# Will this change to a Trainium2 kernel pass its check?

The kernel runs 3 model parts in a row (amd135, samvit, qwen05) on the 8 cores of one Trainium2 chip. It is written with Tile and Bass and kept as a source tree under src/, which a build step joins into one file. The check builds it, runs it in the instruction-level simulator with the race detector on, and compares the outputs with a reference. The source before the change passes.

## The change

~~~diff
--- a/src/amd135/attention.py
+++ b/src/amd135/attention.py
@@ -6,7 +6,7 @@
 from src.common.matmul import accumulate
 from src.common.order import copy_on
 from src.common.routes import PAIR
-BY_ACT = (1, 2, 4, 7, 10)
+BY_ACT = (1, 2, 4, 5, 7, 10)
 BLOCKS = (3, 2, 1, 0)
 SLOTS = (2, 1, 0)
 UNITS = [(j, slot) for j in BLOCKS for slot in SLOTS]
--- a/src/samvit/ffn.py
+++ b/src/samvit/ffn.py
@@ -11,7 +11,7 @@
         self.hT, self.hidT = [a["s.n2.hT"], a["s.other.hT"]], [a[f"s.hid{i}T"] for i in range(2)]
         self.pre, self.hid = ([a[f"s.{n}{i}"] for i in range(2)] for n in ("pre", "hid"))
         self.there, self.back = a["s.there"], a["s.back"]
-        self.ps, self.halves = {}, [0, 0]
+        self.ps, self.sums, self.out = {}, {}, 0
     def do(self, pieces):
         for p in pieces.split():
             getattr(self, p[0])(int(p[1:]))
@@ -46,15 +46,18 @@
         ps, hidT = env.arena.banks("s.ps_down", 7 - i // 2, [P, hi - lo], F32), self.hidT[who]
         w = [env.stream.get(f"s.w_down{g}") for g in range(GROUPS)]
         accumulate(env, ps[:], [(hidT[:, c, :], w[c // BLOCKS][:, c % BLOCKS, lo:hi]) for c in range(hidT.shape[1])])
-        self.halves[who] += 1
-        if who == OTHER:
-            env.dve.tensor_copy(out=self.there[:, lo:hi], in_=ps[:])
-            if self.halves[who] == 2:
-                ffn.share(self.talk, "y", self.there[:], self.back[:])
+        self.sums[i] = ps
+        if len(self.sums) == 4:
+            env.stream.free(*(f"s.w_down{g}" for g in range(GROUPS)))
+    def C(self, i):
+        cols = slice(*column_groups(D)[i % 2])
+        if i < 2:
+            self.env.dve.tensor_copy(out=self.there[:, cols], in_=self.sums[i][:])
+            self.out += 1
         else:
-            env.residual.add(ps[:], slice(lo, hi))
-        if sum(self.halves) == 4:
-            env.stream.free(*(f"s.w_down{g}" for g in range(GROUPS)))
+            self.env.residual.add(self.sums[i][:], cols)
+        if i < 2 and self.out == 2:
+            ffn.share(self.talk, "y", self.there[:], self.back[:])
     def end(self, y, cols):
         env = self.env
         env.dve.tensor_tensor(out=y[:, cols], in0=self.back[:, cols], in1=env.arena["x"][:, cols], op=ALU.add)
--- a/src/schedule.py
+++ b/src/schedule.py
@@ -32,7 +32,7 @@
 from src.samvit.ffn import Ffn
 STAGES = ["setup", *amd_plan.STAGES, *sam_plan.STAGES, *qwen_plan.STAGES]
 LIMIT = 206 * 1024
-FILL = dict(norm="P5", products="A4 F3 A5 F4 D1", turned="F5", scores="D0")
+FILL = dict(norm="A4 P5", products="A5 F3", turn="F4", turned="F5", scores="D1", part1="C1", gather="D0 C0")
 BY_HAND = {ENG.PE, ENG.Activation, ENG.DVE, ENG.SP, ENG.Pool}
 def prepare(env, sbuf, psum):
     bufs = [Buf("x", (P, D), F32, "setup", "q.merge"), *consts.buffers(STAGES[-1]), *root.buffers("setup", STAGES[-1])]
@@ -127,7 +127,7 @@
         env.stream.hold(a["q.all"][:, 0, :].bitcast(BF16))
         handover.store(env, a["a.y"][:], a["a.yall"], env.outs[0])
         for i, (lo, hi) in enumerate(column_groups(SAM_D)):
-            ffn.do(f"D{2 + i}")
+            ffn.do(f"D{2 + i} C{2 + i}")
             ffn.end(a["s.y"], slice(lo, hi))
             handover.rows_to_root(talk, f"y1.{i}", a["s.y"][:, lo:hi], a[f"s.yall{i}"])
         qwen_ffn.run(env)
~~~

## Review

Nothing has been printed yet except the change itself, which moves the feed-forward pieces of samvit into other fill slots and splits the down product from its copy out. What do the pieces of src/samvit/ffn.py allocate, read and free, and in which PSUM banks do they write?

~~~text
$ cat -n src/samvit/ffn.py | sed -n '1,75p'
1	from src.common import ffn, norm
2	from src.common.env import ACT, ALU, BF16, F32, P
3	from src.common.ffn import OTHER, OWN
4	from src.common.matmul import HALF, accumulate, column_groups
5	from src.samvit.config import D, EPS, GROUPS
6	ORDER = ((OWN, 0), (OWN, 1), (OTHER, 0), (OTHER, 1), (OTHER, 2), (OWN, 2))
7	BLOCKS = HALF // P
8	class Ffn:
9	    def __init__(self, env, talk):
10	        self.env, self.talk, a = env, talk, env.arena
11	        self.hT, self.hidT = [a["s.n2.hT"], a["s.other.hT"]], [a[f"s.hid{i}T"] for i in range(2)]
12	        self.pre, self.hid = ([a[f"s.{n}{i}"] for i in range(2)] for n in ("pre", "hid"))
13	        self.there, self.back = a["s.there"], a["s.back"]
14	        self.ps, self.halves = {}, [0, 0]
15	    def do(self, pieces):
16	        for p in pieces.split():
17	            getattr(self, p[0])(int(p[1:]))
18	    def norm(self):
19	        env, col = self.env, lambda n: lambda c: self.env.columns["s"].col(n, c)
20	        norm.ln_features(env, "s.n2", env.arena["x"], col("g_m"), col("b_m"), EPS, (4, 5))
21	    def share(self):
22	        env, x = self.env, self.env.arena["x"]
23	        ffn.share(self.talk, "hT", self.hT[OWN][:], self.hT[OTHER][:])
24	        env.pool.tensor_tensor(out=x[:], in0=x[:], in1=env.arena["s.b_down"][:], op=ALU.add)
25	    def P(self, k):
26	        who, g = ORDER[k]
27	        w, ps = self.env.stream.get(f"s.w_up{g}"), self.env.arena.banks("s.psU", 6 + k % 2, [P, HALF], F32)
28	        accumulate(self.env, ps[:], [(self.hT[who][:, c, :], w[:, c, :]) for c in range(w.shape[1])])
29	        self.ps[k] = ps
30	        if k == len(ORDER) - 1:
31	            self.env.stream.free(*(f"s.w_up{i}" for i in range(GROUPS)))
32	    def A(self, k):
33	        g, pre = ORDER[k][1], self.pre[k % 2]
34	        bias = self.env.arena["s.b_up"][:, g * HALF : (g + 1) * HALF]
35	        self.env.dve.tensor_tensor(out=pre[:], in0=self.ps[k][:], in1=bias, op=ALU.add)
36	        self.env.act.activation(self.hid[k % 2][:], pre[:], ACT.Gelu_apprx_tanh)
37	    def F(self, k):
38	        who, g = ORDER[k]
39	        ps = self.env.arena.banks("s.psH", 5, [P, BLOCKS, P], BF16)
40	        for b in range(BLOCKS):
41	            self.env.pe.transpose(ps[:, b, :], self.hid[k % 2][:, b * P : (b + 1) * P], self.env.consts.ident[:])
42	        self.env.act.copy(self.hidT[who][:, g * BLOCKS : (g + 1) * BLOCKS, :], ps[:])
43	    def D(self, i):
44	        env, who = self.env, (OTHER, OWN)[i // 2]
45	        lo, hi = column_groups(D)[i % 2]
46	        ps, hidT = env.arena.banks("s.ps_down", 7 - i // 2, [P, hi - lo], F32), self.hidT[who]
47	        w = [env.stream.get(f"s.w_down{g}") for g in range(GROUPS)]
48	        accumulate(env, ps[:], [(hidT[:, c, :], w[c // BLOCKS][:, c % BLOCKS, lo:hi]) for c in range(hidT.shape[1])])
49	        self.halves[who] += 1
50	        if who == OTHER:
51	            env.dve.tensor_copy(out=self.there[:, lo:hi], in_=ps[:])
52	            if self.halves[who] == 2:
53	                ffn.share(self.talk, "y", self.there[:], self.back[:])
54	        else:
55	            env.residual.add(ps[:], slice(lo, hi))
56	        if sum(self.halves) == 4:
57	            env.stream.free(*(f"s.w_down{g}" for g in range(GROUPS)))
58	    def end(self, y, cols):
59	        env = self.env
60	        env.dve.tensor_tensor(out=y[:, cols], in0=self.back[:, cols], in1=env.arena["x"][:, cols], op=ALU.add)
~~~

src/samvit/ffn.py uses bank 6 + k % 2 for P, bank 5 for F and 7 - i // 2 for D; pre and hid alternate by k. In which places and in what order does src/schedule.py run the FILL pieces, and what is declared around them?

~~~text
$ cat -n src/schedule.py | sed -n '1,75p'
1	from src import windows
2	from src.amd135 import attention as amd_attention
3	from src.amd135 import ffn as amd_ffn
4	from src.amd135 import merge as amd_merge
5	from src.amd135 import plan as amd_plan
6	from src.amd135 import qkv as amd_qkv
7	from src.amd135 import setup as amd_setup
8	from src.amd135.config import D, LAYERS
9	from src.common import consts, handover, root
10	from src.common.arena import Arena, Buf
11	from src.common.env import BF16, ENG, F32, P
12	from src.common.exchange import Exchange
13	from src.common.flow import Flow
14	from src.common.matmul import column_groups
15	from src.common.residual import Residual
16	from src.common.stream import Stream
17	from src.qwen05 import attention as qwen_attention
18	from src.qwen05 import ffn as qwen_ffn
19	from src.qwen05 import inputs as qwen_inputs
20	from src.qwen05 import merge as qwen_merge
21	from src.qwen05 import output as qwen_output
22	from src.qwen05 import plan as qwen_plan
23	from src.qwen05 import qkv as qwen_qkv
24	from src.qwen05 import setup as qwen_setup
25	from src.samvit import attention as sam_attention
26	from src.samvit import merge as sam_merge
27	from src.samvit import plan as sam_plan
28	from src.samvit import qkv as sam_qkv
29	from src.samvit import setup as sam_setup
30	from src.samvit.config import D as SAM_D
31	from src.samvit.early import Early
32	from src.samvit.ffn import Ffn
33	STAGES = ["setup", *amd_plan.STAGES, *sam_plan.STAGES, *qwen_plan.STAGES]
34	LIMIT = 206 * 1024
35	FILL = dict(norm="P5", products="A4 F3 A5 F4 D1", turned="F5", scores="D0")
36	BY_HAND = {ENG.PE, ENG.Activation, ENG.DVE, ENG.SP, ENG.Pool}
37	def prepare(env, sbuf, psum):
38	    bufs = [Buf("x", (P, D), F32, "setup", "q.merge"), *consts.buffers(STAGES[-1]), *root.buffers("setup", STAGES[-1])]
39	    bufs += [*amd_plan.buffers(), *sam_plan.buffers(), *qwen_plan.buffers()]
40	    env.arena = a = Arena(sbuf, psum, bufs, STAGES, LIMIT)
41	    env.stream = Stream(env, a.top, LIMIT - a.top)
42	    env.exchange = Exchange(env)
43	    env.flow = Flow(env, "flow")
44	def run(env):
45	    a = env.arena
46	    env.consts = consts.Consts(env)
47	    for i in range(2):
48	        env.sp.dma_start(out=a[f"a0.x{i}"][:], in_=env.ins["amd135_x"][i * P : (i + 1) * P, :])
49	    amd_setup.inputs(env)
50	    amd, sam, qwen = windows.plan(env)
51	    env.stream.open(amd[0]["first"][:1])
52	    amd_setup.later_inputs(env)
53	    env.stream.open(amd[0]["first"][1:])
54	    env.consts.parity(env)
55	    amd_qkv.warm(env, 10)
56	    env.columns["a"].turn(5)
57	    env.rank_on_sp = env.sp.partition_id()
58	    amd_setup.own_rows(env)
59	    sam_setup.own_columns(env)
60	    env.residual = Residual(env, a["x"])
61	    env.residual.restart(a["a0.xb"][:])
62	    amd_layer(env, 0, amd[0], a["a1.xb"], first_extras)
63	    amd_layer(env, 1, amd[1], a["a.y"], second_extras)
64	    sam_and_qwen(env, sam, qwen)
65	def first_extras(env, stage):
66	    if stage == "sends":
67	        sam_setup.flips(env)
68	        amd_setup.masks(env)
69	    elif stage == "arrivals":
70	        sam_setup.position_bias(env)
71	        amd_setup.tables(env, "own")
72	        env.residual.settle()
73	    elif stage == "attention":
74	        sam_setup.inputs(env)
75	    elif stage == "hidden":
~~~

The question on src/schedule.py is still open after line 75. What do lines 76 to 150 of the same file run before, between and after the feed-forward pieces?

~~~text
$ cat -n src/schedule.py | sed -n '76,150p'
76	        sam_setup.repeat_rows(env)
77	def second_extras(env, stage):
78	    if stage == "arrivals":
79	        env.columns["s"].turn(5)
80	        env.columns["e"].turn(5)
81	    elif stage == "attention":
82	        qwen_setup.inputs(env)
83	def amd_layer(env, l, window, out, extras):
84	    partner = ("n1T", "nst1") if l else ()
85	    targets = [env.arena[f"a{l}.{n}"] for n in (*partner, "v", "qT", "kT", "mixed", "h1T", "fst1", "back")]
86	    with env.exchange.open(targets, (*(("n", "nst") if l else ()), "k", "v", "q", "mix", "hT", "st", "y")) as talk:
87	        values = amd_qkv.run(env, l, talk, lambda: extras(env, "sends"))
88	        extras(env, "arrivals")
89	        env.stream.hold(values[:, 0, :])
90	        env.stream.open(window["attention"])
91	        extras(env, "attention")
92	        amd_attention.run(env, l, talk)
93	        amd_merge.run(env, l, window["merge"])
94	        amd_ffn.run(env, l, talk, out, window["hidden"], lambda: extras(env, "hidden"))
95	def sam_and_qwen(env, sam, qwen):
96	    a = env.arena
97	    names = ("s.kT1", "s.v1", "s.other.hT", "s.back", "a.yall", "s.yall0", "s.yall1", "e.rows", "e.res", "e.parts", "q.all", "q.parts")
98	    sends = ("k", "v", "hT", "y", "y0", "rows", "res", "eparts", "y1.0", "y1.1", "all", "parts")
99	    with env.exchange.open([a[n] for n in names], sends) as talk:
100	        sam_qkv.run(env, talk, a["a.y"], sam["start"], lambda: qwen_setup.turn_cache(env))
101	        env.stream.hold(a["s.v1"][:, :P])
102	        env.stream.open(sam["attention"])
103	        sam_merge.add_bias(env)
104	        sam_attention.run(env)
105	        handover.rows_to_root(talk, "y0", a["a.y"][:], a["a.yall"])
106	        sam_merge.run(env, sam["merge"])
107	        ffn, early = Ffn(env, talk), Early(env, talk)
108	        early.pick_residual()
109	        ffn.norm()
110	        early.give_rows(a["s.n2.hT"][:])
111	        ffn.share()
112	        early.give_residual()
113	        env.stream.open(sam["early"], thin=True)
114	        ffn.do("P0 A0 P1")
115	        early.up()
116	        ffn.do("F0 A1")
117	        early.down()
118	        ffn.do("P2 F1 A2 P3 F2 A3 P4")
119	        talk.arrive_at_root([handover.rows_at_root(a["a.yall"], "y0")])
120	        early.arrive(qwen_inputs.residual(env))
121	        fill = lambda slot: ffn.do(FILL.get(slot, ""))
122	        first = qwen_qkv.run(env, fill)
123	        env.stream.open(qwen["input"], first)
124	        env.stream.open(qwen["later"])
125	        qwen_attention.run(env, fill)
126	        qwen_merge.run(env, talk, fill)
127	        env.stream.hold(a["q.all"][:, 0, :].bitcast(BF16))
128	        handover.store(env, a["a.y"][:], a["a.yall"], env.outs[0])
129	        for i, (lo, hi) in enumerate(column_groups(SAM_D)):
130	            ffn.do(f"D{2 + i}")
131	            ffn.end(a["s.y"], slice(lo, hi))
132	            handover.rows_to_root(talk, f"y1.{i}", a["s.y"][:, lo:hi], a[f"s.yall{i}"])
133	        qwen_ffn.run(env)
134	        qwen_output.send(env, talk)
135	        talk.arrive_at_root([handover.rows_at_root(a[f"s.yall{i}"], f"y1.{i}") for i in range(2)])
136	        for i, (lo, hi) in enumerate(column_groups(SAM_D)):
137	            handover.store(env, a["s.y"][:, lo:hi], a[f"s.yall{i}"], env.outs[1][:, lo:hi])
138	        qwen_output.run(env, talk)
~~~

The change also adds 5 to BY_ACT in src/amd135/attention.py, and no printed line yet shows what that tuple selects. Which engine work does BY_ACT move?

~~~text
$ cat -n src/amd135/attention.py | sed -n '1,80p'
1	from src.amd135.config import E, KEYS, MINE, SCALE, heads, key_blocks, query, rows
2	from src.common import softmax
3	from src.common.activate import ready
4	from src.common.chain import Chain
5	from src.common.env import ACT, BF16, CORES, F32, P
6	from src.common.matmul import accumulate
7	from src.common.order import copy_on
8	from src.common.routes import PAIR
9	BY_ACT = (1, 2, 4, 7, 10)
10	BLOCKS = (3, 2, 1, 0)
11	SLOTS = (2, 1, 0)
12	UNITS = [(j, slot) for j in BLOCKS for slot in SLOTS]
13	TURNS = {"score": 2, "lower": 3, "rise": 2, "turn": 2, "leave": 2}
14	class Causal(Chain):
15	    def __init__(self, env, l):
16	        super().__init__(env, len(UNITS), TURNS)
17	        a, pre = env.arena, f"a{l}."
18	        self.kT, self.v, self.qT, self.st = (a[pre + n] for n in ("kT", "v", "qT", "ast"))
19	        some = lambda n, count: [a[f"{pre}{n}{i}"] for i in range(count)]
20	        self.low, self.probs, self.pT, self.out = some("low", 3), some("probs", 2), some("pT", 2), some("mix", 4)
21	        self.s = [a.banks(pre + "S", 2 * k, [P, KEYS], F32) for k in range(2)]
22	        self.psP = [a.banks(pre + "psP", 4 + k, [P, 8, P], BF16) for k in range(2)]
23	        self.o = [a.banks(pre + "O", 6 + k, [P, MINE, E], F32) for k in range(2)]
24	        self.mask, self.finished = a["a.mask"], {}
25	    def keys(self, u):
26	        return key_blocks(*UNITS[u]) * P
27	    def col(self, u, k):
28	        j, i = UNITS[u]
29	        c = 16 * j + 4 * k + i
30	        return self.st[:, c : c + 1]
31	    def leaver(self, u):
32	        return "act" if u in BY_ACT else "dve"
33	    def _products(self, u):
34	        j, slot = UNITS[u]
35	        part, n, out = rows(slot), key_blocks(j, slot), []
36	        for b in range(0, n, 4):
37	            e = min(b + 4, n)
38	            args = (self.s[u % 2][:, b * P : e * P], self.qT[part, query(j, slot), :], self.kT[part, b:e, :])
39	            out.append(lambda args=args: self.env.pe.matmul(*args, start=True, stop=True))
40	        return out
41	    def score(self, u):
42	        return [m() for m in self._products(u)][-1]
43	    def score_pair(self, u):
44	        self.flow.wait("pe", *(self.marks["lower"][w - 2] for w in (u, u + 1) if w >= 2))
45	        steps = [m for pair in zip(self._products(u), self._products(u + 1)) for m in pair]
46	        last = [m() for m in steps][-1]
47	        self.marks["score"][u] = self.marks["score"][u + 1] = ("pe", self.flow.mark("pe", last))
48	    def lower(self, u):
49	        n = self.keys(u)
50	        mask = self.mask[:, int(UNITS[u][1] == 1), KEYS - n :]
51	        return softmax.masked_low(self.env, self.s[u % 2][:, :n], mask, self.low[u % 3][:, :n], self.col(u, 0), SCALE)
52	    def rise(self, u):
53	        n = self.keys(u)
54	        return softmax.exponentials(self.env, self.low[u % 3][:, :n], self.col(u, 0), self.probs[u % 2][:, :n], self.col(u, 1))
55	    def turn(self, u):
56	        for b in range(key_blocks(*UNITS[u])):
57	            m = self.env.pe.transpose(self.psP[u % 2][:, b, :], self.probs[u % 2][:, b * P : (b + 1) * P], self.env.consts.ident[:])
58	        return m
59	    def leave(self, u):
60	        n = key_blocks(*UNITS[u])
61	        return copy_on(self.env, self.leaver(u), self.pT[u % 2][:, :n, :], self.psP[u % 2][:, :n, :])
62	    def mix(self, u):
63	        j, slot = UNITS[u]
64	        pairs = [(self.pT[u % 2][:, b, :], self.v[:, b, rows(slot)]) for b in range(key_blocks(j, slot))]
65	        return accumulate(self.env, self.o[j % 2][:, slot, :], pairs, last=True)
66	    def go_mix(self, u):
67	        j, slot = UNITS[u]
68	        self.go("mix", u, *([self.finished[j + 2]] if slot == SLOTS[0] and j + 2 in self.finished else []))
69	    def finish(self, j):
70	        st, last = self.st[:, 16 * j : 16 * j + 16], UNITS.index((j, SLOTS[-1]))
71	        self.flow.wait("dve", self.marks["mix"][last], self.marks["rise"][last])
72	        self.flow.follow("dve", self.env.dve.reciprocal(out=st[:, 8:11], in_=st[:, 4:7]))
73	        inv = st[:, 8 : 8 + MINE].unsqueeze(2).broadcast_to([P, MINE, E])
74	        m = softmax.scale_heads(self.env, self.out[j][:], self.o[j % 2][:], inv)
75	        self.finished[j] = ("dve", self.flow.mark("dve", m))
76	    def order(self):
77	        self.score_pair(0)
78	        self.go("lower", 0), self.go("lower", 1)
79	        self.go("score", 2)
80	        self.go("lower", 2)
~~~

BY_ACT selects in leaver(u) whether copy_on for leave(5) runs on Activation or DVE, through pT[u % 2] and psP[u % 2]. In which order does order() go through the steps, and what does it do on engines for u = 5?

~~~text
$ cat -n src/amd135/attention.py | sed -n '76,135p'
76	    def order(self):
77	        self.score_pair(0)
78	        self.go("lower", 0), self.go("lower", 1)
79	        self.go("score", 2)
80	        self.go("lower", 2)
81	        self.go("rise", 0), self.go("rise", 1)
82	        for u in range(len(UNITS)):
83	            self.go("turn", u)
84	            self.go("leave", u)
85	            if u % 3 == 0 and u + 3 < len(UNITS):
86	                self.score_pair(u + 3)
87	            if u % 3 == 2:
88	                self.go("score", u + 3)
89	            self.go("lower", u + 3)
90	            self.go("rise", u + 2)
91	            if u:
92	                self.go_mix(u - 1)
93	                if u % 3 == 0:
94	                    self.finish(UNITS[u - 1][0])
95	        self.go_mix(len(UNITS) - 1)
96	        self.finish(0)
97	    def tiles(self):
98	        moving = [*self.low, *self.probs, *self.pT, *self.psP, *self.s, *self.o, self.st]
99	        read = {"pe": [self.qT, self.kT, self.v, self.env.consts.ident], "act": [], "dve": [self.mask]}
100	        ends = [((e, self.flow.count[e]), [*moving, *read[e]]) for e in read]
101	        return [*((self.finished[j], [self.out[j]]) for j in BLOCKS), *ends]
102	def run(env, l, talk):
103	    a = env.arena
104	    t, mixed = Causal(env, l), a[f"a{l}.mixed"]
105	    ready(env, ACT.Exp)
106	    t.section("causal", t.order, t.tiles)
107	    for j in BLOCKS:
108	        talk.send("mix", lambda r: _returns(r, j, t.out[j], mixed))
109	    talk.wait("mix", CORES * PAIR, [mixed[:]])
110	def _returns(rank, j, out, mixed):
111	    own, shared = heads(rank)
112	    flat = out[:].rearrange("p s e -> p (s e)")
113	    cols = lambda head, n: mixed[:, head * E : (head + n) * E]
114	    if rank % 2:
115	        return [(2 * j + 1, cols(shared, 2), flat[:, E:]), (2 * j, cols(own, 1), flat[:, :E])]
116	    return [(2 * j, cols(own, 2), flat[:, : 2 * E]), (2 * j + 1, cols(own, 1), flat[:, 2 * E :])]
~~~

The class Causal inherits from Chain in src/common/chain.py, which line 4 of src/amd135/attention.py imports. Which waits does go() place before each step, and do they depend on the engine on which leave runs?

~~~text
$ cat -n src/common/chain.py | sed -n '1,60p'
1	class Chain:
2	    ENGINE = {"score": "pe", "lower": "dve", "rise": "act", "turn": "pe", "mix": "pe"}
3	    READS = {"lower": "score", "rise": "lower", "turn": "rise", "leave": "turn", "mix": "leave"}
4	    FREED = {"score": "lower", "lower": "rise", "rise": "turn", "turn": "leave", "leave": "mix"}
5	    def __init__(self, env, units, turns):
6	        self.env, self.flow, self.units, self.turns = env, env.flow, units, turns
7	        self.marks = {s: {} for s in (*self.ENGINE, "leave")}
8	    def engine(self, stage, u):
9	        return self.ENGINE.get(stage) or self.leaver(u)
10	    def leaver(self, u):
11	        raise NotImplementedError
12	    def go(self, stage, u, *more):
13	        if not 0 <= u < self.units:
14	            return
15	        e, need = self.engine(stage, u), list(more)
16	        if stage in self.READS:
17	            need.append(self.marks[self.READS[stage]][u])
18	        if stage in self.FREED and u >= self.turns[stage]:
19	            need.append(self.marks[self.FREED[stage]][u - self.turns[stage]])
20	        self.flow.wait(e, *need)
21	        self.marks[stage][u] = (e, self.flow.mark(e, getattr(self, stage)(u)))
22	    def section(self, name, order, tiles):
23	        done = {}
24	        with self.env.tc.tile_critical(name=name, done=done):
25	            self.flow.begin()
26	            order()
27	            for (engine, count), some in tiles():
28	                done.setdefault((self.flow.sems[engine], count), []).extend(t[:] for t in some)
~~~

src/schedule.py passes fill into qwen_qkv.run, qwen_attention.run and qwen_merge.run, and no line printed so far shows where fill is called. Where is fill called in src/, with which slot names, and do "turn", "part1" and "gather" exist?

~~~text
$ grep -rnE 'fill\(|fill\b' src
src/qwen05/setup.py:16:    pool.affine_select(out=pick[:], in_=pick[:], compare_op=ALU.not_equal, fill=1.0, base=-1, pattern=[[-2, SEQS]], channel_multiplier=1)
src/qwen05/setup.py:22:        pool.affine_select(out=lo, in_=lo, compare_op=ALU.not_equal, fill=-1.0, base=-(E * h + n), pattern=[[-1, n]], channel_multiplier=1)
src/qwen05/setup.py:23:        pool.affine_select(out=hi, in_=hi, compare_op=ALU.not_equal, fill=1.0, base=-(E * h), pattern=[[-1, n]], channel_multiplier=1)
src/qwen05/merge.py:6:def run(env, talk, fill):
src/qwen05/merge.py:15:    normed(env, "g_m", row[:, :HALF_ROW].bitcast(BF16).rearrange("p (c b) -> p c b", b=MINE), lambda: fill("norm2"))
src/qwen05/merge.py:18:    fill("gather")
src/qwen05/attention.py:7:def run(env, fill):
src/qwen05/attention.py:9:    s, new = _scores(env, fill)
src/qwen05/attention.py:23:        fill(f"part{n}")
src/qwen05/attention.py:28:def _scores(env, fill):
src/qwen05/attention.py:42:            fill("turned")
src/qwen05/attention.py:45:    fill("scores")
src/qwen05/qkv.py:5:def run(env, fill):
src/qwen05/qkv.py:8:    first = normed(env, "g_a", hT[:], lambda: fill("norm"))
src/qwen05/qkv.py:18:    fill("products")
src/qwen05/qkv.py:23:    _turn(env, fill)
src/qwen05/qkv.py:25:def _turn(env, fill):
src/qwen05/qkv.py:31:    fill("turn")
src/samvit/setup.py:31:        pool.affine_select(out=out, in_=out, compare_op=ALU.not_equal, fill=value, base=-31, pattern=[[1, 32]], channel_multiplier=1)
src/schedule.py:121:        fill = lambda slot: ffn.do(FILL.get(slot, ""))
src/schedule.py:122:        first = qwen_qkv.run(env, fill)
src/schedule.py:125:        qwen_attention.run(env, fill)
src/schedule.py:126:        qwen_merge.run(env, talk, fill)
~~~

The fill list shows "turn", "part1" and "gather" exist. Hazards named: hid[1] rewritten by A5 ahead of F3; bank 7 held from D1 to C1; leave(5) moved. The arena behind a[...] and banks() has not been read. Does src/common/arena.py give one fixed tile per name, and what does a new banks() call do?

~~~text
$ cat -n src/common/arena.py | sed -n '1,80p'
1	from dataclasses import dataclass
2	from src.common.env import BANK, BF16
3	ALIGN, BURST = 32, 256
4	SMALL = 1536
5	def aligned(n, size):
6	    a = BURST if size >= BURST else ALIGN
7	    return -(-n // a) * a
8	@dataclass(frozen=True)
9	class Buf:
10	    name: str
11	    shape: tuple
12	    dtype: object
13	    first: str
14	    last: str
15	    @property
16	    def bytes(self):
17	        n = 2 if self.dtype == BF16 else 4
18	        for d in self.shape[1:]:
19	            n *= d
20	        return aligned(n, n)
21	def place(bufs, stages):
22	    at = {s: i for i, s in enumerate(stages)}
23	    end = lambda b: at[b.last] + (b.bytes <= SMALL)
24	    done, offsets = [], {}
25	    for b in sorted(bufs, key=lambda b: -b.bytes):
26	        lo, hi = at[b.first], end(b)
27	        assert lo <= hi, b
28	        alive = sorted((offsets[o.name], o.bytes) for o in done if at[o.first] <= hi and lo <= end(o))
29	        start = 0
30	        for o, size in alive:
31	            if start + b.bytes <= o:
32	                break
33	            start = max(start, aligned(o + size, b.bytes))
34	        assert b.name not in offsets, b.name
35	        offsets[b.name] = start
36	        done.append(b)
37	    return offsets, aligned(max(offsets[b.name] + b.bytes for b in bufs), BURST)
38	class Arena:
39	    def __init__(self, sbuf, psum, bufs, stages, limit):
40	        self.sbuf, self.psum = sbuf, psum
41	        self.bufs = {b.name: b for b in bufs}
42	        self.offsets, self.top = place(bufs, stages)
43	        self.limit = limit
44	        self.tiles = {}
45	        self.count = 0
46	    def __getitem__(self, name):
47	        if name not in self.tiles:
48	            b = self.bufs[name]
49	            self.tiles[name] = self.sbuf.tile(list(b.shape), b.dtype, name=name.replace(".", "_"), offset=self.offsets[name])
50	        return self.tiles[name]
51	    def at(self, name, shape, dtype, offset):
52	        assert offset >= self.top, (name, offset, self.top)
53	        return self.sbuf.tile(list(shape), dtype, name=name.replace(".", "_"), offset=offset)
54	    def banks(self, name, first, shape, dtype):
55	        self.count += 1
56	        return self.psum.tile(list(shape), dtype, name=f"{name.replace('.', '_')}_{self.count}", offset=first * BANK)
~~~

Slots norm, products and turn lie in src/qwen05/qkv.py at lines 8, 18 and 31. In which order do they run, once or several times, and which PSUM banks does the code around them take?

~~~text
$ cat -n src/qwen05/qkv.py | sed -n '1,60p'
1	from src.common.env import ALU, F32, P
2	from src.common.matmul import accumulate
3	from src.qwen05.config import CHUNKS, E, G, KV, MINE, half
4	from src.qwen05.inputs import normed
5	def run(env, fill):
6	    a = env.arena
7	    hT, qk = a["q.hT"], a["q.qk"]
8	    first = normed(env, "g_a", hT[:], lambda: fill("norm"))
9	    wq, wk, wv = (env.stream.get(f"q.w_{n}") for n in "qkv")
10	    ps = a.banks("q.psQ", 2, [P, G + 1, MINE], F32)
11	    for g in range(G):
12	        for k in range(KV):
13	            cols = slice(E * (G * k + g), E * (G * k + g + 1))
14	            accumulate(env, ps[half(k), g, :], [(wq[:, c, cols], hT[:, c, :]) for c in range(CHUNKS)])
15	    accumulate(env, ps[:, G, :], [(wk[:, c, :], hT[:, c, :]) for c in range(CHUNKS)])
16	    psv = a.banks("q.psV", 3, [MINE, P], F32)
17	    accumulate(env, psv[:], [(hT[:, c, :], wv[:, c, :]) for c in range(CHUNKS)])
18	    fill("products")
19	    env.stream.free("q.w_q", "q.w_k", "q.w_v")
20	    bias = env.columns["q"].some("b_qk", G + 1)
21	    env.dve.tensor_tensor(out=qk[:], in0=ps[:], in1=bias.unsqueeze(2).broadcast_to([P, G + 1, MINE]), op=ALU.add)
22	    env.dve.tensor_tensor(out=a["q.vn"][:], in0=psv[:], in1=a["q.b_v"][:], op=ALU.add)
23	    _turn(env, fill)
24	    return first
25	def _turn(env, fill):
26	    a = env.arena
27	    qk, qkb, t = a["q.qk"], a["q.qkb"], a["q.qkt"]
28	    env.act.copy(qkb[:], qk[:])
29	    ps = a.banks("q.psR", 0, [P, G + 1, MINE], F32)
30	    env.pe.matmul(ps[:].rearrange("p g b -> p (g b)"), a["q.turn"][:], qkb[:].rearrange("p g b -> p (g b)"), start=True, stop=True)
31	    fill("turn")
32	    cos, sin = env.columns["q"].col("cos", 0), env.columns["q"].col("sin", 0)
33	    env.dve.tensor_scalar(out=t[:], in0=ps[:], scalar1=sin, scalar2=None, op0=ALU.mult)
34	    out = a["q.qT"][:, :, :G].rearrange("p b g -> p g b")
35	    env.dve.scalar_tensor_tensor(out=out, in0=qk[:, :G, :], scalar=cos, in1=t[:, :G, :], op0=ALU.mult, op1=ALU.add)
36	    env.dve.scalar_tensor_tensor(out=a["q.kn"][:], in0=qk[:, G, :], scalar=cos, in1=t[:, G, :], op0=ALU.mult, op1=ALU.add)
~~~

Slots turned, scores and part1 lie in src/qwen05/attention.py at lines 42, 45 and 23. Which PSUM banks are taken between the slot scores, where D1 now fills bank 7, and the slot part1, where C1 reads it?

~~~text
$ cat -n src/qwen05/attention.py | sed -n '1,75p'
1	from src.common.activate import ready
2	from src.common.env import ACT, ALU, BF16, F32, P
3	from src.qwen05.config import BLOCKS, E, G, KV, MINE, PAST, SCALE, group, half
4	COMBOS = [(b, k) for b in range(MINE) for k in range(KV)]
5	PART = 512
6	PARTS = PAST // PART
7	def run(env, fill):
8	    st, axis = env.arena["q.st"], env.axis
9	    s, new = _scores(env, fill)
10	    least, sums, inv = st[:, 26:27], st[:, 30:35], st[:, 36:37]
11	    env.dve.tensor_scalar(out=least, in0=st[:, 25:26], scalar1=-SCALE, scalar2=None, op0=ALU.mult)
12	    for n in range(PARTS):
13	        cols = slice(n * PART, (n + 1) * PART)
14	        env.act.activation(env.arena["q.probs"][:, cols], s[n][:], ACT.Exp, scale=SCALE, bias=least, accum_out=sums[:, n : n + 1])
15	        if n % 2 == 0:
16	            turned = env.arena.banks("q.psP", 6, [P, BLOCKS // 2, MINE * KV, 32], BF16)
17	        _turn(env, n, turned)
18	        if n == 0:
19	            env.act.activation(sums[:, 4:5], new[:], ACT.Exp, scale=SCALE, bias=least)
20	            _new_token(env, sums[:, 4:5])
21	        if n % 2:
22	            _leave(env, n // 2, turned)
23	        fill(f"part{n}")
24	    env.dve.reduce_sum(out=st[:, 35:36], in_=sums, axis=axis.X)
25	    env.dve.reciprocal(out=inv, in_=st[:, 35:36])
26	    env.dve.tensor_scalar(out=env.arena["q.invE"][:], in0=env.arena["q.places"][:], scalar1=inv, scalar2=None, op0=ALU.mult)
27	    _mix(env)
28	def _scores(env, fill):
29	    a, st, axis = env.arena, env.arena["q.st"], env.axis
30	    qT, kT, kn = a["q.qT"], a["q.kT"], a["q.kn"]
31	    new = a.banks("q.Sn", 4, [P, 1], F32)
32	    for b, k in COMBOS:
33	        env.pe.matmul(new[group(b, k), :], qT[half(k), b, :], kn[half(k), b : b + 1], start=True, stop=True)
34	    top, s = st[:, 20:25], []
35	    env.dve.tensor_copy(out=top[:, 4:5], in_=new[:])
36	    for n in range(PARTS):
37	        cols = slice(n * PART, (n + 1) * PART)
38	        s.append(a.banks("q.S", n, [P, PART], F32))
39	        for b, k in COMBOS:
40	            env.pe.matmul(s[n][group(b, k), :], qT[half(k), b, :], kT[half(k), b, cols], start=True, stop=True)
41	        if n == 0:
42	            fill("turned")
43	        env.dve.reduce_max(out=top[:, n : n + 1], in_=s[n][:], axis=axis.X)
44	    ready(env, ACT.Exp)
45	    fill("scores")
46	    env.dve.reduce_max(out=st[:, 25:26], in_=top, axis=axis.X)
47	    return s, new
48	def _turn(env, n, turned):
49	    per = PART // P
50	    for i in range(per):
51	        block = n * per + i
52	        out = turned[:, block % (BLOCKS // 2)].rearrange("p c g -> p (c g)")
53	        env.pe.transpose(out, env.arena["q.probs"][:, block * P : (block + 1) * P], env.consts.ident[:])
54	def _new_token(env, p):
55	    a = env.arena
56	    env.dve.tensor_scalar(out=a["q.pn"][:], in0=a["q.mine"][:], scalar1=p, scalar2=None, op0=ALU.mult)
57	    ps = a.banks("q.psPn", 5, [MINE, P], BF16)
58	    env.pe.transpose(ps[:], a["q.pn"][:], env.consts.ident[:])
59	    env.dve.tensor_copy(out=a["q.pnT"][:], in_=ps[:])
60	def _leave(env, h, turned):
61	    blocks = slice(h * BLOCKS // 2, (h + 1) * BLOCKS // 2)
62	    env.dve.tensor_copy(out=env.arena["q.pT"][:, blocks], in_=turned[:, :, :, :G])
63	def _mix(env):
64	    a, v = env.arena, env.stream.get("q.v")
65	    pT, vn = a["q.pT"], a["q.vn"]
66	    rows = a["q.pnT"][:].rearrange("t (b k g) -> t k b g", b=MINE, k=KV)
67	    o = a.banks("q.O", 5, [P, MINE, G], F32)
68	    for k in range(KV):
69	        env.pe.matmul(o[half(k)], vn[:, half(k)], rows[:, k, :, :G], start=True, stop=False, skip_group_check=True)
70	    for n in range(BLOCKS):
71	        for b, k in COMBOS:
72	            last = n == BLOCKS - 1
73	            env.pe.matmul(o[half(k), b, :], v[:, b, k, n * E : (n + 1) * E], pT[:, n, KV * b + k, :], start=False, stop=last, skip_group_check=True)
74	        if n == BLOCKS // 2:
75	            _spread(env)
~~~

arena.__getitem__ gives one tile per name, q.psP takes bank 6, and no banks line printed in src/qwen05/attention.py takes 7 between scores and part1. Until which stages do s.there, s.back, s.hid and s.hidT live?

~~~text
$ cat -n src/samvit/plan.py | sed -n '1,65p'
1	from src.common import columns
2	from src.common.arena import Buf
3	from src.common.env import BF16, CORES, F32, P
4	from src.common.matmul import column_groups
5	from src.samvit.config import CHUNKS, D, FH, HEADS
6	STAGES = ["s.qkv", "s.attn", "s.merge", "s.ffn"]
7	LOADED, TURNED = "a0.attn", "a1.qkv"
8	HIDDEN, DOWN = "q.attn", "q.merge"
9	def buffers():
10	    b = lambda n, shape, dtype, first, last=None: Buf("s." + n, shape, dtype, first, last or first)
11	    qkv, attn, merge, ffn = STAGES
12	    return [
13	        *columns.buffers("s", LOADED, TURNED, ffn),
14	        *columns.buffers("eb", "a0.qkv", TURNED, ffn),
15	        *_early(),
16	        b("b_rows", (1, 5 * D + FH), BF16, LOADED, "a0.ffn"),
17	        *(b(f"b_{n}", (P, D), BF16, "a0.ffn", last) for n, last in (("q", qkv), ("k", qkv), ("v", qkv), ("o", merge), ("down", ffn))),
18	        b("b_up", (P, FH), BF16, "a0.ffn", HIDDEN),
19	        b("table", (32, HEADS, 480), BF16, "setup", "a0.qkv"),
20	        b("flips", (32, 4, 32), BF16, "a0.qkv"),
21	        b("bias", (P, HEADS, 2, P), BF16, "a0.qkv", attn),
22	        b("y", (P, D), BF16, DOWN, "q.out"),
23	        *(b(f"yall{i}", (P, CORES - 1, hi - lo), BF16, qkv, "q.out") for i, (lo, hi) in enumerate(column_groups(D))),
24	        b("mixed", (P, D), BF16, attn, merge),
25	        b("mixT", (P, CHUNKS, P), BF16, merge),
26	        b("ast", (P, 64), F32, attn),
27	        b("qT", (P, CHUNKS, P), BF16, qkv, attn),
28	        *(b(f"{n}.sb", (P, D), BF16, qkv) for n in "qk"),
29	        *(b(f"kT{i}", (P, CHUNKS, P), BF16, qkv, ("q.out", attn)[i]) for i in range(2)),
30	        *(b(f"v{i}", (P, D), BF16, qkv, ("q.out", attn)[i]) for i in range(2)),
31	        *(b(f"low{i}", (P, 2, 256), F32, attn) for i in range(3)),
32	        b("seen", (P, 1), BF16, attn),
33	        *(b(f"probs{i}", (P, 2, 256), BF16, attn) for i in range(2)),
34	        *(b(f"pT{i}", (P, 4, P), BF16, attn) for i in range(2)),
35	        *(x for n, s in (("n1", qkv), ("n2", ffn)) for x in (b(n + ".xn", (P, D), BF16, s), b(n + ".hT", (P, CHUNKS, P), BF16, s, "q.out" if n == "n2" else s), b(n + ".stats", (P, 16), F32, s))),
36	        b("other.hT", (P, CHUNKS, P), BF16, qkv, HIDDEN),
37	        *(b(f"hid{i}T", (P, FH // P, P), BF16, ffn, DOWN) for i in range(2)),
38	        *(b(f"pre{i}", (P, 512), F32, ffn, HIDDEN) for i in range(2)),
39	        *(b(f"hid{i}", (P, 512), BF16, ffn, HIDDEN) for i in range(2)),
40	        b("there", (P, D), F32, HIDDEN, "q.out"),
41	        b("back", (P, D), F32, qkv, DOWN),
42	    ]
43	def _early():
44	    b = lambda n, shape, dtype, first="s.ffn", last="q.in": Buf("e." + n, shape, dtype, first, last)
45	    return [
46	        b("h", (P, CHUNKS, 16), BF16, last="q.out"),
47	        b("rows", (P, CHUNKS, 16), BF16, "s.qkv"),
48	        b("xs", (P, CORES, CHUNKS, 2), F32, last="q.out"),
49	        b("res", (P, CHUNKS, 2), F32, "s.qkv"),
50	        b("pre", (P, 3, 16), F32),
51	        b("hid", (P, 3, 16), BF16),
52	        b("part", (P, CORES, CHUNKS, 2), F32, last="q.out"),
53	        b("parts", (P, CORES, CHUNKS, 2), F32, "s.qkv"),
54	        b("y", (P, CHUNKS, 2), BF16, "q.in"),
55	    ]
~~~

For bank 7 only q.psP on line 16 of src/qwen05/attention.py is open: its shape may reach from bank 6 into bank 7 while D1's sum lies there. What are BLOCKS, MINE, KV, PAST and the bank size BANK?

~~~text
$ grep -rnE '^(.*\b(BLOCKS|MINE|KV|PAST|BANK|PSUM|HALF|SEQS)\b.*) = ' src
src/qwen05/config.py:4:SEQS, MINE = 16, 2
src/qwen05/config.py:5:KV, G, E = 2, 7, 64
src/qwen05/config.py:6:PAST, BLOCKS = 2048, 16
src/samvit/early.py:6:BLOCKS = 3
src/samvit/ffn.py:7:BLOCKS = HALF // P
src/common/env.py:9:BANK = 2048
src/common/matmul.py:2:HALF = 512
src/common/hidden.py:4:BLOCKS = HALF // P
src/amd135/config.py:13:MINE = 3
src/amd135/attention.py:10:BLOCKS = (3, 2, 1, 0)
~~~

PAST is 2048, BLOCKS 16, MINE 2, KV 2, so q.psP has 8 x 4 x 32 x 2 = 2048 bytes, one BANK, and bank 7 stays free. The remaining open point is hid[1], which A5 fills ahead of F3. Does the check on the changed kernel show outputs that differ from the reference?

## Verdict

1. The change puts A5 ahead of F3 in the slot products, splits D into sum (D) and copy (C), sends y in gather, and moves leave(5) to Activation.
2. leave(5): Chain.go adds the marks of turn(5) and mix(3) whatever the engine; turn(7) and mix(5) wait for leave(5)'s mark. Marks precede their waits in emission. Closed.
3. Bank 7: D1's sum lives from scores to part1. q.psP on bank 6 has 8 x 4 x 32 x 2 = 2048 bytes, one BANK; the banks lines read for attention use 0 to 6. D0 follows C1. Closed.
4. hid: the arena gives one tile per name, and A and F use hid[k % 2]. Before: A3 (line 118), A4, F3, A5, so F3 read hid[1] before A5 wrote it. Now A3, A4, A5, F3: A5 (OWN, 2) overwrites A3 (OTHER, 1) unread. F3 comes after A5 and puts the wrong activations into hidT[OTHER], blocks 4 to 7. D0 and D1 form a wrong y from it, which C0 sends to the partner. The tile is written and live, so no bad read follows. This weighs most: wrong values in output 1.

Forecast: wrong values.

## The check

~~~text
tile_stack_amd135_samvit_qwen05.py: 51 modules, 1956 lines
Relative error of output 0 in the simulator: 6.340e-03
Relative error of output 1 in the simulator: 1.947e-01
Relative error of output 2 in the simulator: 8.552e-03
E   AssertionError: relative error 1.946524e-01 > 2e-2 in output 1
E   assert 0.194652384698941 < 0.02
1 failed
~~~

## Finding the cause

The check shows output 1 with relative error 1.947e-01 above 2e-2, while outputs 0 and 2 stay below it, which agrees with hid[1] being overwritten. Is the order of A5 and F3 in the slot products the whole cause, so that output 1 meets the limit once F3 stands first?

In src/samvit/ffn.py A(k) writes hid[k % 2] (line 36) and F(k) transposes hid[k % 2] (line 41), and src/common/arena.py gives one fixed tile per name. A3 fills hid[1] at line 118 of src/schedule.py. The FILL line of the change runs "A5 F3" in the slot products, where the old order had F3 ahead of A5. A5, with 5 % 2 = 1, therefore writes ORDER[5] = (OWN, 2) over the unread ORDER[3] = (OTHER, 1). F3 then copies this into blocks 4 to 7 of hidT[OTHER], and D0 and D1 multiply it into the y that C0 sends to the partner.

~~~diff
--- a/src/schedule.py
+++ b/src/schedule.py
@@ -32,7 +32,7 @@
 from src.samvit.ffn import Ffn
 STAGES = ["setup", *amd_plan.STAGES, *sam_plan.STAGES, *qwen_plan.STAGES]
 LIMIT = 206 * 1024
-FILL = dict(norm="A4 P5", products="A5 F3", turn="F4", turned="F5", scores="D1", part1="C1", gather="D0 C0")
+FILL = dict(norm="A4 P5", products="F3 A5", turn="F4", turned="F5", scores="D1", part1="C1", gather="D0 C0")
 BY_HAND = {ENG.PE, ENG.Activation, ENG.DVE, ENG.SP, ENG.Pool}
 def prepare(env, sbuf, psum):
     bufs = [Buf("x", (P, D), F32, "setup", "q.merge"), *consts.buffers(STAGES[-1]), *root.buffers("setup", STAGES[-1])]
~~~

The check likely passes: F3 reads hid[1] before A5 overwrites it, so output 1 returns below 2e-2, and outputs 0 and 2 stay near 6.3e-03 and 8.6e-03. The other moves of the change stay as they are.

~~~text
tile_stack_amd135_samvit_qwen05.py: 51 modules, 1956 lines
Relative error of output 0 in the simulator: 6.340e-03
Relative error of output 1 in the simulator: 7.968e-03
Relative error of output 2 in the simulator: 8.552e-03
1 passed
~~~

## Why

In src/samvit/ffn.py, A(k) writes the tile hid[k % 2] and F(k) transposes it for hidT. The arena gives one tile per name, so A3 and A5 share hid[1]. The change's FILL line in src/schedule.py ran "A5 F3" in the slot products. A5 therefore replaced the activations of (OTHER, 1) with those of (OWN, 2) before F3 transposed them, and hidT[OTHER], from which D0 and D1 form the y for the partner, got wrong values. The check reported relative error 1.947e-01 in output 1. Swapping just these two pieces brought it to 7.968e-03, and the check passed.

In these runs, the orders that passed ran F(k) before A(k + 2) for each k from 0 to 3, and the order that failed broke this at k = 3.

Read before the verdict: src/samvit/ffn.py:1-75, src/schedule.py:1-75, src/schedule.py:76-150, src/amd135/attention.py:1-80, src/amd135/attention.py:76-135, src/common/chain.py:1-60, src/common/arena.py:1-80, src/qwen05/qkv.py:1-60, src/qwen05/attention.py:1-75, src/samvit/plan.py:1-65.
